# Will this change to a Trainium2 kernel pass its check?

The kernel runs 4 model parts in a row (falcon, t5enc, olmo, t5dec) on the 8 cores of one Trainium2 chip. It is written with Tile and Bass and kept as a source tree under src/, which a build step joins into one file. The check builds it, runs it in the instruction-level simulator with the race detector on, and compares the outputs with a reference. The source before the change passes.

## The change

~~~diff
--- a/src/common/columns.py
+++ b/src/common/columns.py
@@ -41,13 +41,6 @@
     scale = k.put("scale", [P, sums.shape[-1]], F32)
     norms.inverse_root(k, scale[:], sums[:], 1.0 / D, eps, slice(0, P))
     return scale
-def full_scale(k, x, bank, eps):
-    n = x.shape[-1]
-    sq = k.put("squared", [P, KT, n], BF)
-    k.act.activation(out=sq[:], in_=x, func=ACT.Square)
-    out = k.arena.bank(bank, [P, n], F32)
-    accumulate(k, out[:], [(k.consts.ones[:], sq[:, kt, :]) for kt in range(KT)])
-    return root(k, out, eps)
 def scaled(k, out, x, scale, parts=((0, 3), (3, 6), (11, 16), (6, 11))):
     for lo, hi in parts:
         engine = k.pool if hi == KT else k.dve
--- a/src/common/exchange.py
+++ b/src/common/exchange.py
@@ -1,12 +1,16 @@
 from contextlib import contextmanager
-from src.common.dims import BF, CORES, GROUP, KT, OWN, P, SHARE
+from src.common.dims import BF, CORES, GROUP, KT, OWN, P, PAIR, SHARE
+REPEAT = dict(repeat="R p f -> S p R f")
+STACK = dict(repeat="R p f -> S (R p) f")
 class Gathered:
-    def __init__(self, tile):
-        self.tile = tile
+    def __init__(self, tile, blocks=PAIR):
+        self.tile, self.count, self.part = tile, blocks, (tile[:], REPEAT)
+    def _view(self):
+        return self.tile[:].rearrange("p r (k j t) -> p r k j t", k=KT, t=SHARE)
     def moving(self, kt):
-        return self.tile[:].rearrange("p r (k j t) -> p r k j t", k=KT, t=SHARE)[:, :, kt].rearrange("p r j t -> p j r t")
+        return self._view()[:, :, kt].rearrange("p r j t -> p j r t")
     def blocks(self, j):
-        return self.tile[:].rearrange("p r (k j t) -> p r k j t", k=KT, t=SHARE)[:, :, :, j].rearrange("p r k t -> p k r t")
+        return self._view()[:, :, :, j].rearrange("p r k t -> p k r t")
 def travel(k, lane, moves, pattern):
     counted = not k.stage.startswith("d_")
     with k.tc.collective(replica_groups=GROUP, shared_outs=[dst for dst, _ in moves], sems=len(moves) + counted, stream=lane) as cc:
@@ -29,8 +33,6 @@
 OWNERS = dict(rearrange="R (S t) f -> S (R t) f", sizes={"t": SHARE})
 def scatter_rows(k, dst, src):
     travel(k, lane(k), [(dst, src)], OWNERS)
-REPEAT = dict(repeat="R p f -> S p R f")
-STACK = dict(repeat="R p f -> S (R p) f")
 @contextmanager
 def joint(k, parts, key="rows", apart=False):
     counted, n = not k.stage.startswith("d_"), len(parts)
--- a/src/common/plan.py
+++ b/src/common/plan.py
@@ -16,7 +16,7 @@
         offset += int(size * KB)
     return out
 def heads(when, size, offset):
-    return {name: at((offset + i * size * KB, size, when)) for i, name in enumerate(("qt", "kt", "v"))}
+    return {name: at((offset + int(i * size * KB), size, when)) for i, name in enumerate(("qt", "kt", "v"))}
 SPOTS = {
     "ident": always(CONST, 256),
     "sel": always(CONST + 256, 128),
--- a/src/common/publish.py
+++ b/src/common/publish.py
@@ -48,14 +48,17 @@
                     dst = out[block * P : (block + 1) * P, n * WIDE : (n + 1) * WIDE].rearrange("(r t) c -> r t c", t=SHARE)
                     k.sp.dma_start(out=dst, in_=every[:, i, at : at + SHARE, :])
     on_first(k, store)
-def activations(k, x, out, blocks):
+def activations(k, y, out, blocks):
     flips = k.ring(k.banks[-2:])
     for b in blocks:
-        row = k.put(f"orow{b}", [P, D], BF)
+        row, natural = k.put(f"orow{b}", [P, D], BF), k.put("nat", [P, KT, P], BF)
+        for half in range(2):
+            tiles = slice(half * 8, half * 8 + 8)
+            k.copy(natural[:, tiles].rearrange("p k (r t) -> p k r t", r=CORES), y.blocks(b)[:, tiles])
         for half in range(2):
             flat = flips.next([P, KT // 2, P], BF)
             for i in range(KT // 2):
-                k.pe.transpose(out=flat[:, i, :], in_=x[:, half * 8 + i, b * P : (b + 1) * P], identity=k.consts.ident[:])
+                k.pe.transpose(out=flat[:, i, :], in_=natural[:, half * 8 + i, :], identity=k.consts.ident[:])
             k.copy(row[:, half * (D // 2) : (half + 1) * (D // 2)].rearrange("p (k c) -> p k c", c=P), flat[:])
         on_first(k, lambda: k.sp.dma_start(out=out[b * P : (b + 1) * P, :], in_=row[:]))
         yield busy(1.1)
--- a/src/olmo/layer.py
+++ b/src/olmo/layer.py
@@ -4,7 +4,7 @@
 from src.common.parts import OLMO
 from src.common.plan import HIGH
 from src.olmo import attn, mlp, qkv
-def main(k, x, before, vecs, late, later, memory):
+def main(k, x, before, vecs, late, later, memory, gain_next):
     k = k.at("o_in", HIGH, "main")
     xt = yield from as_is(k, x[OLMO.first], OLMO.first)
     k.quiet.remove("t5enc")
@@ -15,6 +15,6 @@
     x1t = yield from attn.steps(k.at("o_attn", HIGH), xt, heads, vecs["g_a2"])
     yield join(before.up)
     yield fork(Side(publish.rows(k, x, OLMO, k.outs[1], "y1_main"), True))
-    y = yield from mlp.steps(k.at("o_mlp", HIGH), x1t, vecs["g_m2"], before, late, later, memory)
+    y = yield from mlp.steps(k.at("o_mlp", HIGH), x1t, vecs["g_m2"], before, late, later, memory, gain_next)
     return y
 
--- a/src/olmo/mlp.py
+++ b/src/olmo/mlp.py
@@ -1,21 +1,24 @@
-from src.common import norms
-from src.common.chains import fork, until
-from src.common.dims import ACT, ALU, BF, CORES, KT, P
+from concourse import bass
+from src.common import flip, norms
+from src.common.chains import busy, fork, idle, until
+from src.common.dims import ACT, ALU, BF, CORES, D, F32, KT, OWN, P, SHARE, WIDE
+from src.common.exchange import Gathered, joint
 from src.common.glu import Glu
 from src.common.partial import keep_in
 from src.common.parts import OLMO
+from src.common.proj import accumulate
 from src.common.stream import Runs
 from src.olmo import config as c
-def steps(k, x1, gain, before, late, later, memory):
+def steps(k, x1, gain, before, late, later, memory, gain_next):
     total = before.x1
     weights = *(Runs(k.stream, f"olmo.{name}", c.RUN) for name in ("w_gate", "w_up")), None
-    normed = norms.Normed(k, total, OLMO, norms.rms_norm, c.EPS, gain, natural=True)
-    mlp = Glu(k, ACT.Silu, c.TILES, lambda q: x1, OLMO, "hid", keep_in(k, total), weights, normed.chains.get)
+    mlp = Glu(k, ACT.Silu, c.TILES, lambda q: x1, OLMO, "hid", keep_in(k, total), weights)
     used = lambda m: m % 2 and k.stream.done(f"olmo.w_gate{m // 2}", f"olmo.w_up{m // 2}")
     for i, step in enumerate(mlp.up(used)):
         yield step
         if i == 1:
             late(k)
+            own = own_tokens(k, x1)
     norms.warm(k)
     memory.start()
     yield fork(memory.chain)
@@ -24,14 +27,36 @@
     k.quiet.append("olmo")
     yield from mlp.down()
     k.stream.done("olmo.w_down")
-    yield until(normed.done(OLMO.first))
-    k.quiet.remove("olmo")
-    return added(k, x1.all(), normed.tiles[OLMO.first])
-def added(k, x1t, ht):
-    y = k.at("d_in").put("xt", [P, KT, c.TOKENS], BF)
-    natural = lambda t, b: t[:, :, b * P : (b + 1) * P].rearrange("p k (r t) -> p k r t", r=CORES)
-    for b in range(c.BLOCKS):
-        for engine, tiles in ((k.dve, slice(0, 12)), (k.pool, slice(12, KT))):
-            engine.tensor_tensor(out=natural(y, b)[:, tiles], in0=natural(x1t, b)[:, tiles], in1=ht.blocks(b)[:, tiles], op=ALU.add)
-    return y
+    there, q = k.at("d_in"), OLMO.first
+    h, y = Gathered(there.put("h", [P, CORES, KT * SHARE], BF), 1), Gathered(there.put("xt", [P, CORES, KT * OWN], BF))
+    with joint(k, [h.part, y.part]) as send:
+        k.quiet.remove("olmo")
+        yield until(mlp.rows.done)
+        xn = k.put("xn", [P, WIDE], BF, skip=q * WIDE * 2)
+        norms.rms_norm(k, total[q], xn, q, c.EPS)
+        yield idle(norms.NORM, True)
+        rows = flip.pair_to_channels(k, xn, q, gain, natural=True)
+        k.dve.tensor_tensor(out=rows[:], in0=rows[:], in1=own[:], op=ALU.add)
+        yield from send_normed(k, rows, gain_next, lambda src: send(0, src))
+        send(1, rows[:].rearrange("p k i -> p (k i)"))
+    yield idle(norms.GATHER - 1.0)
+    return h, y
+def own_tokens(k, x1):
+    own = k.put("last", [P, KT, OWN], BF)
+    view = x1.tile[:].rearrange("p r (m j s) -> p (r m) j s", m=2, s=P)
+    for j in range(c.BLOCKS):
+        k.act.dma_start(out=own[:, :, j * SHARE : (j + 1) * SHARE], in_=view[:, :, j, bass.ds(k.shared["me"] * SHARE, SHARE)], allow_slow_non_contiguous=True)
+    return own
+def send_normed(k, rows, gain, send):
+    x = rows[:, :, 0:SHARE]
+    sq, h, part = k.put("last", [P, KT, SHARE], BF, skip=1024), k.put("last", [P, KT, SHARE], BF, skip=1536), k.put("last", [P, KT, SHARE], F32, skip=2048)
+    k.act.activation(out=sq[:], in_=x, func=ACT.Square)
+    k.dve.tensor_tensor(out=part[:], in0=x, in1=gain[:].unsqueeze(2).to_broadcast([P, KT, SHARE]), op=ALU.mult)
+    yield idle(1.0, True)
+    sums, scale = k.arena.bank(k.banks[2], [P, SHARE], F32), k.put("stat", [P, SHARE], F32, skip=1344)
+    accumulate(k, sums[:], [(k.consts.ones[:], sq[:, kt, :]) for kt in range(KT)])
+    norms.inverse_root(k, scale[:], sums[:], 1.0 / D, c.EPS, slice(0, P))
+    k.dve.tensor_tensor(out=h[:], in0=part[:], in1=scale[:].unsqueeze(1).to_broadcast([P, KT, SHARE]), op=ALU.mult)
+    yield busy(0.5, True)
+    send(h[:].rearrange("p k t -> p (k t)"))
 
--- a/src/olmo/plan.py
+++ b/src/olmo/plan.py
@@ -20,7 +20,7 @@
     "x1own": at((QKV, 1, "o_out o_out")),
     "gate": at((WORK + 36 * KB, 4, "o_mlp o_mlp")),
     "hid": at((QKV, 4, "o_mlp o_mlp")),
-    "ht": at((HT + 8 * KB, 8, "o_mlp o_mlp")),
+    "last": at((QKV + 9 * KB, 3, "o_mlp o_mlp")),
 }
 ATTENTION = AttentionBanks((4, 5), (6,), 7, ())
 
--- a/src/schedule.py
+++ b/src/schedule.py
@@ -62,6 +62,6 @@
     normed, y, tail = yield from falcon.main(k, state, soon, in_qkv, in_falcon, entry)
     y, tail = yield from t5enc.main(k, normed, y, tail, flat, vecs["enc"], in_t5enc)
     kept = memory.Memory(k.at("d_in", LOW))
-    y = yield from olmo.main(k, y, tail, vecs["olmo"], in_olmo, in_decoder, kept)
-    yield from t5dec.main(k, y, vecs["dec"], kept.chain, lambda here, loads: send(here, "t5dec", loads))
+    h, y = yield from olmo.main(k, y, tail, vecs["olmo"], in_olmo, in_decoder, kept, vecs["dec"]["g_a"])
+    yield from t5dec.main(k, h, y, vecs["dec"], kept.chain, lambda here, loads: send(here, "t5dec", loads))
 
--- a/src/t5dec/attn.py
+++ b/src/t5dec/attn.py
@@ -1,24 +1,32 @@
+from concourse import bass
 from src.common import columns
 from src.common.attention import Attention
 from src.common.chains import busy, idle
-from src.common.dims import ALU, BF, F32, HEADS_DIM, KT, P
+from src.common.dims import ALU, BF, CORES, F32, HEADS_DIM, KT, P
 from src.common.exchange import joint
 from src.common.plan import HIGH
 from src.t5dec import config as c
 N = c.TOKENS
-def heads_of(k, name, h, spot, scale):
+def own_tiles(k, spot, y):
+    own = k.put(spot, [P, 2, N], BF)
+    view = y.blocks(0)[:, bass.ds(k.shared["me"] * 2, 2)]
+    for m in range(2):
+        k.act.dma_start(out=own[:, m, :].rearrange("p (r t) -> p r t", r=CORES), in_=view[:, m], allow_slow_non_contiguous=True)
+    return own
+def heads_of(k, name, moving, spot, scale):
     out, banks = k.put(spot, [P, 2, N], BF), k.ring()
     for m in range(2):
         psum = banks.next([P, N], F32)
-        cost = columns.project(k, k.stream.use("t5dec." + name), lambda kt: h[:, kt, :], psum[:], m)
+        cost = columns.project(k, k.stream.use("t5dec." + name), moving, psum[:], m)
         k.dve.tensor_scalar(out=out[:, m, :], in0=psum[:], scalar1=scale, scalar2=None, op0=ALU.mult)
         yield busy(cost)
     return out
-def values(k, h):
-    v, w, out = k.put("v", [P, 1, HEADS_DIM], BF), k.stream.use("t5dec.w_v"), k.ring(HIGH[2:]).next([P, HEADS_DIM], F32)
-    for kt in range(KT):
-        k.pe.matmul(out[:], lhsT=h[:, kt, :], rhs=w.part(kt, 0, HEADS_DIM), start=kt == 0, stop=kt == KT - 1)
-    k.copy(v[:, 0, :], out[:])
+def values(k, moving):
+    vt = yield from heads_of(k, "w_v", moving, "vt", 1.0)
+    v, flat = k.put("v", [P, 1, HEADS_DIM], BF), k.arena.bank(HIGH[3], [P, 2, P], BF)
+    for m in range(2):
+        k.pe.transpose(out=flat[:, m, :], in_=vt[:, m, :], identity=k.consts.ident[:])
+    k.copy(v[:, 0, :].rearrange("p (m t) -> p m t", m=2), flat[:])
     return v
 def attend(k, name, banks, q, keys, v, key_blocks, band, x, x1, gain, late=None):
     mixt, own = k.put("mixt", [P, 2, N], BF), k.put("own", [P, 2, N], BF)
--- a/src/t5dec/layer.py
+++ b/src/t5dec/layer.py
@@ -6,27 +6,19 @@
 from src.t5dec import attn, plan
 from src.t5dec import config as c
 N = c.TOKENS
-def main(k, y, vecs, memories, loads):
-    k = k.at("d_in", HIGH, "main")
-    x = y[:, :, 0:N]
-    x_own = columns.own_tiles(k, "own2", x)
-    h, gains = k.put("h", [P, KT, N], BF), vecs["g_a"][:].unsqueeze(2).to_broadcast([P, KT, N])
-    k.dve.tensor_tensor(out=h[:], in0=x, in1=gains, op=ALU.mult)
-    scale = columns.full_scale(k, x, HIGH[3], c.EPS)
-    yield busy(1.1)
-    columns.scaled(k, h, h, scale)
-    k = k.at("d_self", HIGH)
-    q = yield from attn.heads_of(k, "w_q", h, "qt", c.SCALE)
-    keys = yield from attn.heads_of(k, "w_k", h, "kt", 1.0)
-    v = attn.values(k, h)
-    yield busy(2.1)
+def main(k, h, y, vecs, memories, loads):
+    k = k.at("d_self", HIGH, "main")
+    x_own = attn.own_tiles(k, "own2", y)
+    q = yield from attn.heads_of(k, "w_q", h.moving, "qt", c.SCALE)
+    keys = yield from attn.heads_of(k, "w_k", h.moving, "kt", 1.0)
+    v = yield from attn.values(k, h.moving)
     k.stream.done("t5dec.w_q", "t5dec.w_k", "t5dec.w_v")
     x1 = k.put("own2", [P, 2, N], F32, skip=512)
     h = yield from attn.attend(k, "w_o", plan.ONE_BLOCK, q, keys, v, 1, lambda h, qb: k.consts.causal[:, P:], x_own, x1, vecs["g_c"])
     k.shared["y2"] = Side(publish.activations(k.at("d_cross", LOW), y, k.outs[2], range(2)))
     k.stream.done("t5dec.w_o")
     k = k.at("d_cross", HIGH)
-    q = yield from attn.heads_of(k, "w_cq", h, "qt", c.SCALE)
+    q = yield from attn.heads_of(k, "w_cq", lambda kt: h[:, kt, :], "qt", c.SCALE)
     k.stream.done("t5dec.w_cq")
     yield join(memories)
     loads(k, c.cross_loads(k.ins))
--- a/src/t5dec/plan.py
+++ b/src/t5dec/plan.py
@@ -9,7 +9,9 @@
     "mrow4": at((QKV + 12 * KB, 4, "d_in d_self")),
     "memt": at((WORK + 36 * KB, 4, "d_in d_self")),
     "mkey": at((WORK + 40 * KB, 1, "d_in d_self")),
-    **heads("d_self d_cross", 1, QKV + 9 * KB),
+    **heads("d_self d_cross", 0.5, QKV + 9 * KB),
+    "vt": at((QKV + 10 * KB + 512, 0.5, "d_self d_self")),
+    "nat": at((HT + 8 * KB, 4, "d_cross d_cross")),
     **{name: low + high for (name, low), high in zip(attention("d_self d_self", HT + 8 * KB, 128).items(), attention("d_cross d_cross").values())},
     "xt": at((HT + 24 * KB, 8, "d_in d_mlp")),
     "h": at((WORK + 24 * KB, 4, "d_in d_mlp")),
~~~

## Review

The diff moves the olmo MLP end into a joint exchange and gives src/t5dec/plan.py new spots "vt" and "nat", with "xt" and "h" kept from d_in. From that hunk: which offsets, sizes and stage spans do all the t5dec spots have, and which of them share bytes with "vt", "nat", "xt" or "h"?

~~~text
$ cat -n src/t5dec/plan.py | sed -n '1,60p'
1	from src.common.plan import CROSS, HT, KB, QKV, ROWS, WORK, Y, AttentionBanks, at, attention, heads
2	SPOTS = {
3	    "kc": at((CROSS, 4, "d_in d_mlp")),
4	    "vc": at((CROSS + 4 * KB, 4, "d_in d_mlp")),
5	    "wkv": at((WORK + 8 * KB, 16, "d_in d_self")),
6	    "mrow": at((WORK, 8, "d_in d_self")),
7	    "mrow2": at((WORK + 28 * KB, 8, "d_in d_self")),
8	    "mrow3": at((HT + 16 * KB, 8, "d_in d_self")),
9	    "mrow4": at((QKV + 12 * KB, 4, "d_in d_self")),
10	    "memt": at((WORK + 36 * KB, 4, "d_in d_self")),
11	    "mkey": at((WORK + 40 * KB, 1, "d_in d_self")),
12	    **heads("d_self d_cross", 1, QKV + 9 * KB),
13	    **{name: low + high for (name, low), high in zip(attention("d_self d_self", HT + 8 * KB, 128).items(), attention("d_cross d_cross").values())},
14	    "xt": at((HT + 24 * KB, 8, "d_in d_mlp")),
15	    "h": at((WORK + 24 * KB, 4, "d_in d_mlp")),
16	    "mixf": at((HT, 4, "d_self d_cross")),
17	    "yf": at((HT + 4 * KB, 4, "d_self d_mlp")),
18	    "squared": at((ROWS + 8 * KB, 4, "d_in d_mlp")),
19	    "squares": at((ROWS + 12 * KB, 1, "d_in d_mlp")),
20	    "scale": at((ROWS + 13 * KB, 0.5, "d_in d_mlp")),
21	    "own": at((ROWS + 13 * KB + 512, 1, "d_in d_mlp")),
22	    "own2": at((ROWS + 14 * KB + 512, 1.5, "d_in d_mlp")),
23	    "orow": at((HT + 8 * KB, 4, "d_mlp d_mlp")),
24	    "orow0": at((HT + 16 * KB, 4, "d_cross d_cross")),
25	    "orow1": at((HT + 20 * KB, 4, "d_cross d_cross")),
26	    "gate": at((WORK + 36 * KB, 4, "d_mlp d_mlp")),
27	    "hid": at((QKV, 4, "d_mlp d_mlp")),
28	    "hidf": at((WORK, 12, "d_mlp d_mlp")),
29	    "wco": at((WORK + 28 * KB, 8, "d_cross d_cross")),
30	    "down0": at((WORK + 12 * KB, 8, "d_mlp d_mlp")),
31	    "down1": at((WORK + 28 * KB, 8, "d_mlp d_mlp")),
32	    "down2": at((HT + 12 * KB, 4, "d_mlp d_mlp")),
33	}
34	ONE_BLOCK = AttentionBanks((4, 5), (6,), 7, ())
35	MEMORY = AttentionBanks((4, 0), (6, 2), 7, ())
~~~

The lines showed "xt" at HT+24 KB for 8 KB and "h" at WORK+24 KB for 4 KB, both d_in to d_mlp, "mrow4" at QKV+12 KB, and the d_self attention() starting at HT+8 KB. From the import in line 1: what does attention() place for d_cross by default, what are HT, QKV, WORK and ROWS, and what does a stage span mean?

~~~text
$ cat -n src/common/plan.py | sed -n '1,80p'
1	KB = 1024
2	STAGES = (
3	    "start f_in f_qkv f_attn f_out f_mlp e_in e_qkv e_attn e_out e_mlp "
4	    "o_in o_qkv o_attn o_out o_mlp d_in d_self d_cross d_mlp"
5	).split()
6	CONST, ROWS, CROSS, HT, QKV, WORK, Y, STREAM, TOP = (n * KB for n in (0, 6, 26, 34, 66, 82, 123, 147, 207))
7	def at(*places):
8	    return [(offset, int(size * KB), *when.split()) for offset, size, when in places]
9	def always(offset, size):
10	    return [(offset, size, "start", "d_mlp")]
11	def attention(when, offset=WORK, keys=1024):
12	    sizes = {"s": keys // 128, "p": keys / 256, "pt": keys / 256, "mix": 1, "qpad": 2, "mixt": max(keys / 256, 0.5)}
13	    out = {}
14	    for name, size in sizes.items():
15	        out[name] = at((offset, size, when))
16	        offset += int(size * KB)
17	    return out
18	def heads(when, size, offset):
19	    return {name: at((offset + i * size * KB, size, when)) for i, name in enumerate(("qt", "kt", "v"))}
20	SPOTS = {
21	    "ident": always(CONST, 256),
22	    "sel": always(CONST + 256, 128),
23	    "norm": always(CONST + 384, 512),
24	    "pick": always(CONST + 2304, 128),
25	    "ones": always(CONST + 2432, 256),
26	    "causal": always(CONST + 2688, 512),
27	    "eps": always(CONST + 3200, 32),
28	    "vecs": always(CONST + 3232, 992),
29	    "onesf": always(CONST + 4224, 512),
30	    "stat": always(CONST + 4736, 1408),
31	    "x": at((ROWS, 8, "start d_mlp")),
32	    "xn": at((ROWS + 8 * KB, 4, "start o_mlp")),
33	    "hown": at((ROWS + 12 * KB, 4, "start o_mlp")),
34	    "yrow": at((ROWS + 16 * KB, 4, "start d_mlp")),
35	    "ysend": at((Y + 16 * KB, 8, "start d_mlp")),
36	    "ysend2": at((CROSS, 8, "start e_out")),
37	    "yrecv": at((Y, 16, "f_attn d_mlp")),
38	    "stream": always(STREAM, TOP - STREAM),
39	}
40	def merged(*tables):
41	    spots = {}
42	    for table in tables:
43	        for name, places in table.items():
44	            spots.setdefault(name, []).extend(places)
45	    order = {s: i for i, s in enumerate(STAGES)}
46	    live = [(name, o, o + n, order[a], order[b]) for name, places in spots.items() for o, n, a, b in places]
47	    for i, (name, lo, hi, a, b) in enumerate(live):
48	        assert lo % 32 == 0 and hi <= TOP and a <= b, name
49	        for other, lo2, hi2, a2, b2 in live[:i]:
50	            assert hi <= lo2 or hi2 <= lo or b < a2 or b2 < a, f"{name} and {other} share bytes"
51	    return spots
52	LOW, HIGH = (0, 1, 2, 3), (4, 5, 6, 7)
53	class AttentionBanks:
54	    def __init__(self, scores, probs, mix, proj):
55	        self.scores, self.probs, self.mix, self.proj = scores, probs, mix, proj
~~~

Lines 40-51 of src/common/plan.py refuse overlapping spots with meeting stage spans; d_cross attention lies at WORK, so "nat" does not meet it. Open hazards: early d_in tiles against o_mlp tiles, the joint's semaphore counts, "xn" and "stat" bytes, the own-token reads, the "nat" reuse, bank orders. From the diff's joint(k, [h.part, y.part]): who increments and waits on its semaphores, and what does a Gathered buffer get?

~~~text
$ cat -n src/common/exchange.py | sed -n '1,80p'
1	from contextlib import contextmanager
2	from src.common.dims import BF, CORES, GROUP, KT, OWN, P, SHARE
3	class Gathered:
4	    def __init__(self, tile):
5	        self.tile = tile
6	    def moving(self, kt):
7	        return self.tile[:].rearrange("p r (k j t) -> p r k j t", k=KT, t=SHARE)[:, :, kt].rearrange("p r j t -> p j r t")
8	    def blocks(self, j):
9	        return self.tile[:].rearrange("p r (k j t) -> p r k j t", k=KT, t=SHARE)[:, :, :, j].rearrange("p r k t -> p k r t")
10	def travel(k, lane, moves, pattern):
11	    counted = not k.stage.startswith("d_")
12	    with k.tc.collective(replica_groups=GROUP, shared_outs=[dst for dst, _ in moves], sems=len(moves) + counted, stream=lane) as cc:
13	        left = dict(local_sem=cc.sems[-1]) if counted else {}
14	        incs = [cc.remote_dma_broadcast_einops(dst, src, remote_sem=sem, **pattern, **left) for sem, (dst, src) in zip(cc.sems, moves)]
15	        if counted:
16	            cc.wait_inc(cc.sems[-1], len(moves) * k.pool.remote_dma_broadcast_local_sem_inc, acquire_for_writing=[src for _, src in moves])
17	        for sem, inc, (dst, _) in zip(cc.sems, incs, moves):
18	            cc.wait_inc(sem, inc, acquire=[dst])
19	LANES = 4
20	def lane(k):
21	    k.lanes[0] += 1
22	    return k.channel, k.lanes[0] % LANES
23	def gather_pair(k, spot, skip, hown):
24	    tile = k.put(spot, [P, CORES, KT * OWN], BF, skip)
25	    travel(k, lane(k), [(tile[:], hown[:].rearrange("p k i -> p (k i)"))], REPEAT)
26	    return Gathered(tile)
27	def gather_small(k, dst, src):
28	    travel(k, k.channel, [(dst[:], src)], REPEAT)
29	OWNERS = dict(rearrange="R (S t) f -> S (R t) f", sizes={"t": SHARE})
30	def scatter_rows(k, dst, src):
31	    travel(k, lane(k), [(dst, src)], OWNERS)
32	REPEAT = dict(repeat="R p f -> S p R f")
33	STACK = dict(repeat="R p f -> S (R p) f")
34	@contextmanager
35	def joint(k, parts, key="rows", apart=False):
36	    counted, n = not k.stage.startswith("d_"), len(parts)
37	    k.lanes[0] += 1
38	    k.quiet.append(key)
39	    with k.tc.collective(replica_groups=GROUP, shared_outs=[dst for dst, _ in parts], sems=(1 + counted) * n, stream=(k.channel, key, k.lanes[0] % LANES)) as cc:
40	        def send(j, src):
41	            left = dict(local_sem=cc.sems[n + j]) if counted else {}
42	            inc = cc.remote_dma_broadcast_einops(parts[j][0], src, remote_sem=cc.sems[j], **parts[j][1], **left)
43	            if counted:
44	                cc.wait_inc(cc.sems[n + j], k.pool.remote_dma_broadcast_local_sem_inc, acquire_for_writing=[src], block_collective=apart and j < n - 1)
45	            cc.wait_inc(cc.sems[j], inc, acquire=[parts[j][0]])
46	        yield send
47	    k.quiet.remove(key)
~~~

The joint takes two semaphores per part outside the d_ stages, keys its stream by channel, "rows" and lane, and acquires each destination on the remote count. From the diff's own_tiles, joint and quiet uses: where is shared["me"] set and on which engines, and who else opens a joint or reads quiet?

~~~text
$ grep -rnE '"me"|\bjoint\(|quiet|own_tiles|full_scale|Normed\(|\.rows\b|def copy|def put|"last"|"stat"|skip=|lanes|\.lane\b' src
src/schedule.py:33:    k.shared["me"] = k.act.partition_id()
src/common/flip.py:4:    hown = k.put("hown", [P, KT, OWN], BF, skip=q * KT * OWN * 2)
src/common/heads_out.py:5:    return [k.put("mixt", [P, 2, P], BF, skip=b * 4 * P) for b in range(blocks)]
src/common/heads_out.py:10:        self.rows = PartialRows(k, part, tile, lambda i, q, j: tile(q, j)[:, i, :], w, 2, take, banks, bias, bias_tiles, then)
src/common/heads_out.py:16:            self.running.append(self.rows.groups(self.pairs.pop(0), self.banks))
src/common/partial.py:18:        together = joint(k, [(tile[:], OWNERS) for tile in got]) if k.quiet and k.channel != "tail" else nullcontext()
src/common/partial.py:29:                            yield until(lambda: not k.quiet)
src/common/partial.py:67:    return {q: k.put(spot, [P, WIDE], dtype, skip=q * WIDE * size) for q in pairs}
src/common/publish.py:39:    yield until(lambda: not k.quiet)
src/common/publish.py:63:    flat, mine = k.arena.bank(k.banks[2], [P, 2, P], BF), k.put("own", [P, HEADS_DIM], BF, skip=512)
src/common/arena.py:8:    def put(self, stage, spot, shape, dtype, skip=0):
src/common/inputs.py:14:        tile = self.k.put("vecs", [P, columns], BF, skip=self.used)
src/common/plan.py:30:    "stat": always(CONST + 4736, 1408),
src/common/columns.py:19:        self.tile = k.put("squares", [CORES, n], F32, skip=n * 4)
src/common/columns.py:21:def own_tiles(k, spot, x):
src/common/columns.py:23:    k.act.dma_start(out=own[:], in_=x[:, bass.ds(k.shared["me"] * 2, 2), :])
src/common/columns.py:44:def full_scale(k, x, bank, eps):
src/common/attention.py:9:        self.low, self.total = k.slots("stat", 32, 8, 256), k.slots("stat", 32, 4, 512)
src/common/attention.py:29:        self.pts, self.mixes, self.inverses = k.slots("pt", 2 * most, 2), k.slots("mix", 512, 2), k.slots("stat", 32, 4, 640)
src/common/attention.py:33:            self.pads = [k.put("qpad", [P, self.heads, P], BF, skip=i * 1024) for i in range(2)]
src/common/exchange.py:21:    k.lanes[0] += 1
src/common/exchange.py:22:    return k.channel, k.lanes[0] % LANES
src/common/exchange.py:35:def joint(k, parts, key="rows", apart=False):
src/common/exchange.py:37:    k.lanes[0] += 1
src/common/exchange.py:38:    k.quiet.append(key)
src/common/exchange.py:39:    with k.tc.collective(replica_groups=GROUP, shared_outs=[dst for dst, _ in parts], sems=(1 + counted) * n, stream=(k.channel, key, k.lanes[0] % LANES)) as cc:
src/common/exchange.py:47:    k.quiet.remove(key)
src/common/glu.py:28:        self.rows = PartialRows(self.k, self.part, lambda q, j: self.hid, lhs, self.w_down, self.tiles, self.take, self.banks, then=self.then)
src/common/glu.py:31:            yield from self.rows.groups(q, self.banks)
src/common/glu.py:54:        with joint(k, [(tile[:], REPEAT) for tile in full], "columns") as send:
src/common/glu.py:57:                    hid = k.put("hid", [P, counts[m // 2], n], BF, skip=m * n * 2)
src/common/heads.py:4:        tiles = lambda spot, shape: {q: k.put(spot, shape, BF, skip=q * PAIR * HEADS_DIM * 2) for q in pairs}
src/common/norms.py:18:        self.k, self.part = k, k.put("norm", [P, QUADS, count, width], F32, skip=128 * q)
src/common/norms.py:19:        self.both = k.put("norm", [P, count, 2], F32, skip=128 * q + 96 * count)
src/common/norms.py:59:        xn = k.put("xn", [P, WIDE], BF, skip=q * WIDE * 2)
src/common/norms.py:65:            yield until(lambda: not k.quiet)
src/common/kernel.py:10:        self.arena, self.turns, self.lanes = Arena(sbuf, psum, spots), [0], [0]
src/common/kernel.py:12:        self.quiet = []
src/common/kernel.py:25:    def put(self, spot, shape, dtype, skip=0):
src/common/kernel.py:27:    def slots(self, spot, size, count, skip=0):
(76 lines in all)
~~~

The act engine sets shared["me"] at src/schedule.py:33, partial.py:18 opens another joint when quiet is filled outside the "tail" channel, partial.py:29 and norms.py:65 wait for quiet; the list was cut at 40 of 76 lines. From partial.py in that result: does the olmo down exchange close its joint before the new one opens, who writes total, and can mlp.rows.done ever hold while quiet holds "olmo" or "rows"?

~~~text
$ cat -n src/common/partial.py | sed -n '1,80p'
1	from contextlib import nullcontext
2	from src.common.chains import Side, busy, fork, idle, until
3	from src.common.dims import ALU, BANK, BF, D, F32, OWN, P, PAIR, QUADS, WIDE
4	from src.common.exchange import OWNERS, joint, scatter_rows
5	from src.common.pipeline import Evacuation, Group, chain, side_by_side
6	from src.common.proj import COLUMN
7	BANKS = D // BANK
8	FLIGHT, EVACUATION = 7.0, 4.0
9	class PartialRows:
10	    def __init__(self, k, part, held, lhs, w, k_tiles, take, banks, bias=None, bias_tiles=(), then=None):
11	        self.k, self.part, self.held, self.lhs, self.w, self.k_tiles, self.take, self.bias = k, part, held, lhs, w, k_tiles, take, bias
12	        self.banks, self.left, self.constants, self.then = banks, len(part.pairs), [k.consts.sel, *bias_tiles], then
13	    def groups(self, q, banks):
14	        k = self.k
15	        yield until(lambda: k.free)
16	        place = k.free.pop(0)
17	        got = [k.receives.take(place + j * D * 2, [P, D], BF) for j in range(PAIR)]
18	        together = joint(k, [(tile[:], OWNERS) for tile in got]) if k.quiet and k.channel != "tail" else nullcontext()
19	        with together as send:
20	            for j in range(PAIR):
21	                yield until(lambda: k.sends)
22	                spot, skip = room = k.sends.pop(0)
23	                piece, per = k.put(spot, [P, D], BF, skip), min(len(banks.places), 2)
24	                cost = per * self.k_tiles * BANK * COLUMN
25	                for n in range(0, BANKS, per):
26	                    k.pipeline.run(k, [self._group(q, j, m, banks, piece) for m in range(n, n + per)])
27	                    if n + per == BANKS:
28	                        if k.channel == "tail":
29	                            yield until(lambda: not k.quiet)
30	                        send(j, piece[:]) if send else scatter_rows(k, got[j][:], piece[:])
31	                        k.sends.append(room)
32	                        wait = cost + k.wire.send(FLIGHT) + EVACUATION
33	                        if j == PAIR - 1:
34	                            yield fork(Side(self._sums(q, got, place, wait), True))
35	                    yield busy(cost)
36	    def _group(self, q, j, n, banks, piece):
37	        cols, out = slice(n * BANK, (n + 1) * BANK), banks.next([P, BANK], F32)
38	        pairs = [(self.lhs(i, q, j), self.w.part(i, cols.start, cols.stop)) for i in range(self.k_tiles)]
39	        reads = [self.held(q, j), *(self.w.of(i, cols.start) for i in range(self.k_tiles))]
40	        return Group(out, chain(out[:], pairs), reads, self.k.copier(piece, piece[:, cols], out[:]))
41	    def _sums(self, q, got, place, wait):
42	        k = self.k
43	        yield idle(k.wait(wait), True)
44	        out = self.banks.next([P, WIDE], F32)
45	        term = lambda j: lambda n: (k.consts.sel[:, j, :], got[j][:, n * WIDE : (n + 1) * WIDE])
46	        terms = [term(j) for j in range(PAIR)] + [self.bias] * (self.bias is not None)
47	        outs = [out[n * OWN : (n + 1) * OWN, :] for n in range(QUADS)]
48	        k.pipeline.run(k, [Group(out, side_by_side(outs, terms), [*got, *self.constants], self.take(q, out))])
49	        k.free.append(place)
50	        self.left -= 1
51	        yield busy(len(terms) * WIDE * COLUMN, True)
52	        if self.then:
53	            yield fork(self.then(q))
54	    def done(self):
55	        return self.left == 0
56	    def run(self, banks):
57	        for q in self.part.pairs:
58	            yield from self.groups(q, banks)
59	def keep_in(k, outs):
60	    return lambda q, psum: k.copier(outs[q], outs[q][:], psum[:])
61	def add_to(k, xs, outs):
62	    def take(q, psum):
63	        emit = lambda: k.dve.tensor_tensor(out=outs[q][:], in0=psum[:], in1=xs[q][:], op=ALU.add)
64	        return Evacuation("dve", emit, [getattr(xs[q], "tile", xs[q]), outs[q]])
65	    return take
66	def rows_of(k, spot, dtype, pairs, size):
67	    return {q: k.put(spot, [P, WIDE], dtype, skip=q * WIDE * size) for q in pairs}
~~~

partial.py:17-35 closes each down joint inside groups(), the sums run as a forked Side that waits for no quiet, so mlp.rows.done can hold while the new joint is open. Open: early release of o_mlp bytes by the d_in puts. From kernel.py:10 Arena: how does put place a tile, also where an older live tile lies on the same bytes?

~~~text
$ cat -n src/common/arena.py | sed -n '1,60p'
1	from src.common import plan
2	class Arena:
3	    def __init__(self, sbuf, psum, spots):
4	        self.sbuf, self.psum, self.spots, self.count = sbuf, psum, spots, 0
5	    def _name(self, spot):
6	        self.count += 1
7	        return f"{spot}_{self.count}"
8	    def put(self, stage, spot, shape, dtype, skip=0):
9	        at = plan.STAGES.index(stage)
10	        for offset, size, a, b in self.spots[spot]:
11	            if plan.STAGES.index(a) <= at <= plan.STAGES.index(b):
12	                break
13	        else:
14	            raise ValueError(f"{spot} is not live in {stage}")
15	        columns = size_of(dtype)
16	        for n in shape[1:]:
17	            columns *= n
18	        assert skip + columns <= size, f"{spot}: {shape} at {skip} takes more than {size} bytes"
19	        return self.sbuf.tile(list(shape), dtype, name=self._name(spot), offset=offset + skip)
20	    def bank(self, bank, shape, dtype):
21	        return self.psum.tile(list(shape), dtype, name=self._name("bank"), offset=bank * 2 * plan.KB)
22	class Ring:
23	    def __init__(self, take, places):
24	        self.take, self.places, self.turn = take, places, 0
25	    def next(self, shape, dtype):
26	        place = self.places[self.turn % len(self.places)]
27	        self.turn += 1
28	        return self.take(place, shape, dtype)
29	def size_of(dtype):
30	    return {"float32": 4, "bfloat16": 2, "int32": 4}[str(dtype).split(".")[-1]]
~~~

arena.py:8-19 places every tile at a fixed offset in one sbuf pool, and "nat", put in a forked Side, lies at HT+8 KB, where "orow" of d_mlp lies too; what the library does to the older tile was not shown. From the hunk on src/t5dec/layer.py: is the "y2" Side joined before d_mlp tiles are put?

~~~text
$ cat -n src/t5dec/layer.py | sed -n '1,70p'
1	from src.common import columns, norms, publish
2	from src.common.chains import Side, busy, fork, join
3	from src.common.dims import ACT, ALU, BF, F32, KT, P
4	from src.common.glu import WideGlu
5	from src.common.plan import HIGH, LOW
6	from src.t5dec import attn, plan
7	from src.t5dec import config as c
8	N = c.TOKENS
9	def main(k, y, vecs, memories, loads):
10	    k = k.at("d_in", HIGH, "main")
11	    x = y[:, :, 0:N]
12	    x_own = columns.own_tiles(k, "own2", x)
13	    h, gains = k.put("h", [P, KT, N], BF), vecs["g_a"][:].unsqueeze(2).to_broadcast([P, KT, N])
14	    k.dve.tensor_tensor(out=h[:], in0=x, in1=gains, op=ALU.mult)
15	    scale = columns.full_scale(k, x, HIGH[3], c.EPS)
16	    yield busy(1.1)
17	    columns.scaled(k, h, h, scale)
18	    k = k.at("d_self", HIGH)
19	    q = yield from attn.heads_of(k, "w_q", h, "qt", c.SCALE)
20	    keys = yield from attn.heads_of(k, "w_k", h, "kt", 1.0)
21	    v = attn.values(k, h)
22	    yield busy(2.1)
23	    k.stream.done("t5dec.w_q", "t5dec.w_k", "t5dec.w_v")
24	    x1 = k.put("own2", [P, 2, N], F32, skip=512)
25	    h = yield from attn.attend(k, "w_o", plan.ONE_BLOCK, q, keys, v, 1, lambda h, qb: k.consts.causal[:, P:], x_own, x1, vecs["g_c"])
26	    k.shared["y2"] = Side(publish.activations(k.at("d_cross", LOW), y, k.outs[2], range(2)))
27	    k.stream.done("t5dec.w_o")
28	    k = k.at("d_cross", HIGH)
29	    q = yield from attn.heads_of(k, "w_cq", h, "qt", c.SCALE)
30	    k.stream.done("t5dec.w_cq")
31	    yield join(memories)
32	    loads(k, c.cross_loads(k.ins))
33	    yield fork(k.shared["y2"])
34	    behind = lambda: loads(k.at("d_mlp"), c.late_loads(k.ins, (0, 2)))
35	    h = yield from attn.attend(k, "w_co", plan.MEMORY, q, k.shared["kc"], k.shared["vc"], c.MEMORY // P, None, x1, x1, vecs["g_m"], behind)
36	    norms.warm_gelu(k)
37	    k.stream.done("t5dec.w_co")
38	    loads(k.at("d_mlp"), c.late_loads(k.ins, (1,)))
39	    k = k.at("d_mlp", HIGH)
40	    use = k.stream.use
41	    w_down = lambda i, r, j: use(f"t5dec.w_down{i}").tiles[0][:, r, j, :]
42	    places = [("hidf", 0), ("hidf", 4096), ("hidf", 8192)]
43	    mlp = WideGlu(k, ACT.Gelu_apprx_tanh, c.TILES, h, use("t5dec.w_gate"), use("t5dec.w_up"), w_down, places)
44	    yield from mlp.up()
45	    outs = [k.arena.bank(bank, [P, N], F32) for bank in HIGH[:2]]
46	    yield from mlp.down([out[:] for out in outs], slice(0, N))
47	    own = k.put("own", [P, 2, N], BF)
48	    for m in range(2):
49	        k.dve.tensor_tensor(out=own[:, m, :], in0=outs[m][:], in1=x1[:, m, :], op=ALU.add)
50	    publish.own_columns(k, own, k.outs[3])
~~~

layer.py:33 forks "y2" at d_cross after the d_self attention; "nat" ends at HT+12 KB where "down2" begins, and no join of y2 stood in those lines, so "orow" stays to be weighed. From the diff's "last" at QKV+9 KB and "h"/"xt" put during o_mlp: which spots lie at QKV or are live in o_mlp?

~~~text
$ grep -rnE 'QKV( |,|\)|\+)|o_mlp"|d_mlp"|\.stage\b|"orow"' src
src/common/publish.py:67:    row = k.put("orow", [P, CORES, HEADS_DIM], BF)
src/common/plan.py:4:    "o_in o_qkv o_attn o_out o_mlp d_in d_self d_cross d_mlp"
src/common/plan.py:6:CONST, ROWS, CROSS, HT, QKV, WORK, Y, STREAM, TOP = (n * KB for n in (0, 6, 26, 34, 66, 82, 123, 147, 207))
src/common/plan.py:10:    return [(offset, size, "start", "d_mlp")]
src/common/plan.py:31:    "x": at((ROWS, 8, "start d_mlp")),
src/common/plan.py:32:    "xn": at((ROWS + 8 * KB, 4, "start o_mlp")),
src/common/plan.py:33:    "hown": at((ROWS + 12 * KB, 4, "start o_mlp")),
src/common/plan.py:34:    "yrow": at((ROWS + 16 * KB, 4, "start d_mlp")),
src/common/plan.py:35:    "ysend": at((Y + 16 * KB, 8, "start d_mlp")),
src/common/plan.py:37:    "yrecv": at((Y, 16, "f_attn d_mlp")),
src/common/exchange.py:11:    counted = not k.stage.startswith("d_")
src/common/exchange.py:36:    counted, n = not k.stage.startswith("d_"), len(parts)
src/common/kernel.py:15:        self.stage, self.banks, self.channel = "start", None, None
src/common/kernel.py:21:        here.stage, here.banks, here.channel = stage, banks or self.banks, channel or self.channel
src/common/kernel.py:26:        return self.arena.put(self.stage, spot, shape, dtype, skip)
src/t5dec/layer.py:34:    behind = lambda: loads(k.at("d_mlp"), c.late_loads(k.ins, (0, 2)))
src/t5dec/layer.py:38:    loads(k.at("d_mlp"), c.late_loads(k.ins, (1,)))
src/t5dec/layer.py:39:    k = k.at("d_mlp", HIGH)
src/t5dec/plan.py:1:from src.common.plan import CROSS, HT, KB, QKV, ROWS, WORK, Y, AttentionBanks, at, attention, heads
src/t5dec/plan.py:3:    "kc": at((CROSS, 4, "d_in d_mlp")),
src/t5dec/plan.py:4:    "vc": at((CROSS + 4 * KB, 4, "d_in d_mlp")),
src/t5dec/plan.py:9:    "mrow4": at((QKV + 12 * KB, 4, "d_in d_self")),
src/t5dec/plan.py:12:    **heads("d_self d_cross", 1, QKV + 9 * KB),
src/t5dec/plan.py:14:    "xt": at((HT + 24 * KB, 8, "d_in d_mlp")),
src/t5dec/plan.py:15:    "h": at((WORK + 24 * KB, 4, "d_in d_mlp")),
src/t5dec/plan.py:17:    "yf": at((HT + 4 * KB, 4, "d_self d_mlp")),
src/t5dec/plan.py:18:    "squared": at((ROWS + 8 * KB, 4, "d_in d_mlp")),
src/t5dec/plan.py:19:    "squares": at((ROWS + 12 * KB, 1, "d_in d_mlp")),
src/t5dec/plan.py:20:    "scale": at((ROWS + 13 * KB, 0.5, "d_in d_mlp")),
src/t5dec/plan.py:21:    "own": at((ROWS + 13 * KB + 512, 1, "d_in d_mlp")),
src/t5dec/plan.py:22:    "own2": at((ROWS + 14 * KB + 512, 1.5, "d_in d_mlp")),
src/t5dec/plan.py:23:    "orow": at((HT + 8 * KB, 4, "d_mlp d_mlp")),
src/t5dec/plan.py:26:    "gate": at((WORK + 36 * KB, 4, "d_mlp d_mlp")),
src/t5dec/plan.py:27:    "hid": at((QKV, 4, "d_mlp d_mlp")),
src/t5dec/plan.py:28:    "hidf": at((WORK, 12, "d_mlp d_mlp")),
src/t5dec/plan.py:30:    "down0": at((WORK + 12 * KB, 8, "d_mlp d_mlp")),
src/t5dec/plan.py:31:    "down1": at((WORK + 28 * KB, 8, "d_mlp d_mlp")),
src/t5dec/plan.py:32:    "down2": at((HT + 12 * KB, 4, "d_mlp d_mlp")),
src/olmo/layer.py:18:    y = yield from mlp.steps(k.at("o_mlp", HIGH), x1t, vecs["g_m2"], before, late, later, memory)
src/olmo/plan.py:1:from src.common.plan import CROSS, HT, KB, QKV, WORK, AttentionBanks, at, attention, heads
(65 lines in all)
~~~

publish.py:67 puts "orow" in own_columns, which layer.py:50 calls at the end; t5dec "mrow4" starts at QKV+12 KB, where "last" ends, but the list was cut before the olmo spots. From the diff's src/olmo/plan.py hunk: which olmo spots lie at QKV+9 KB in o_mlp, where is the olmo x1 tile that own_tokens reads, and what lies under "h" and "xt"?

~~~text
$ cat -n src/olmo/plan.py | sed -n '1,30p'
1	from src.common.plan import CROSS, HT, KB, QKV, WORK, AttentionBanks, at, attention, heads
2	SPOTS = {
3	    "early": at((WORK, 24, "e_mlp o_qkv"), (WORK + 8 * KB, 16, "o_mlp o_mlp")),
4	    "cross": at((CROSS, 8, "e_mlp o_out")),
5	    "extra": at((WORK + 28 * KB, 8, "o_out o_mlp")),
6	    **heads("o_qkv o_attn", 1, QKV + 9 * KB),
7	    "rope": at((WORK + 24 * KB, 8, "o_in o_qkv")),
8	    "turned": at((WORK + 32 * KB, 4, "o_qkv o_qkv")),
9	    "spin": at((QKV + 12 * KB, 4, "o_qkv o_qkv")),
10	    "junk": at((QKV, 1, "o_qkv o_qkv")),
11	    **attention("o_attn o_attn", WORK, 256),
12	    "xt": at((HT + 24 * KB, 8, "o_in o_mlp")),
13	    "mixf": at((WORK + 8 * KB, 8, "o_attn o_out")),
14	    "x1t": at((HT, 8, "o_attn d_in")),
15	    "squared": at((QKV + 9 * KB, 4, "o_out o_out")),
16	    "squares": at((QKV + 13 * KB, 2, "o_attn o_out")),
17	    "scale": at((QKV + 15 * KB, 1, "o_out o_out")),
18	    "xown": at((QKV + KB, 1, "o_qkv o_out")),
19	    "own": at((QKV + 2 * KB, 2, "o_out o_out")),
20	    "x1own": at((QKV, 1, "o_out o_out")),
21	    "gate": at((WORK + 36 * KB, 4, "o_mlp o_mlp")),
22	    "hid": at((QKV, 4, "o_mlp o_mlp")),
23	    "ht": at((HT + 8 * KB, 8, "o_mlp o_mlp")),
24	}
25	ATTENTION = AttentionBanks((4, 5), (6,), 7, ())
~~~

"x1t" lies at HT for 8 KB from o_attn to d_in; no olmo o_mlp spot meets "last" at QKV+9 to 12 KB or "h" at WORK+24 to 28 KB, and olmo "xt" lies under the new "xt", whose last reader is unread. From own_tokens and the heads_of hunk: is the x1 tile laid out as (r, m, j, s), and does columns.project accept the four-axis moving view?

~~~text
$ cat -n src/common/columns.py | sed -n '1,80p'
1	from concourse import bass
2	from src.common import norms
3	from src.common.dims import ACT, ALU, BF, CORES, D, F32, KT, P
4	from src.common.exchange import REPEAT, STACK
5	from src.common.proj import COLUMN, accumulate
6	FLIGHT, HALF, SMALL = 7.5, 6.5, 5.0
7	class Wide:
8	    def __init__(self, k, spot, n):
9	        self.tile, self.n = k.put(spot, [P, CORES, 2 * n], BF), n
10	        self.part = self.tile[:], REPEAT
11	    def moving(self, kt):
12	        return self.tile[:, kt // 2, kt % 2 * self.n : (kt % 2 + 1) * self.n]
13	    def all(self):
14	        return self.tile[:].rearrange("p r (m t) -> p (r m) t", m=2)
15	def flat(own):
16	    return own.rearrange("p m t -> p (m t)")
17	class Squares:
18	    def __init__(self, k, n):
19	        self.tile = k.put("squares", [CORES, n], F32, skip=n * 4)
20	        self.part = self.tile[:], STACK
21	def own_tiles(k, spot, x):
22	    own = k.put(spot, [P, 2, x.shape[-1]], BF)
23	    k.act.dma_start(out=own[:], in_=x[:, bass.ds(k.shared["me"] * 2, 2), :])
24	    return own
25	def project(k, w, moving, out, m):
26	    accumulate(k, out, [(w.part(kt, m * P, (m + 1) * P), moving(kt)) for kt in range(KT)])
27	    return KT * out.shape[-1] * COLUMN
28	def own_squares(k, x, bank):
29	    n = x.shape[-1]
30	    sq = k.put("squared", [P, 2, n], BF)
31	    k.act.activation(out=sq[:], in_=x, func=ACT.Square)
32	    out, row = k.arena.bank(bank, [1, n], F32), k.put("squares", [1, n], F32)
33	    accumulate(k, out[:], [(k.consts.ones[:, 0:1], sq[:, m, :]) for m in range(2)])
34	    k.dve.tensor_copy(row[:], out[:])
35	    return row[:]
36	def spread_scale(k, squares, bank, eps):
37	    out = k.arena.bank(bank, [P, squares.tile.shape[-1]], F32)
38	    k.pe.matmul(out[:], lhsT=k.consts.onesf[0:CORES, :], rhs=squares.tile[:], start=True, stop=True)
39	    return root(k, out, eps)
40	def root(k, sums, eps):
41	    scale = k.put("scale", [P, sums.shape[-1]], F32)
42	    norms.inverse_root(k, scale[:], sums[:], 1.0 / D, eps, slice(0, P))
43	    return scale
44	def full_scale(k, x, bank, eps):
45	    n = x.shape[-1]
46	    sq = k.put("squared", [P, KT, n], BF)
47	    k.act.activation(out=sq[:], in_=x, func=ACT.Square)
48	    out = k.arena.bank(bank, [P, n], F32)
49	    accumulate(k, out[:], [(k.consts.ones[:], sq[:, kt, :]) for kt in range(KT)])
50	    return root(k, out, eps)
51	def scaled(k, out, x, scale, parts=((0, 3), (3, 6), (11, 16), (6, 11))):
52	    for lo, hi in parts:
53	        engine = k.pool if hi == KT else k.dve
54	        view = scale[:].unsqueeze(1).to_broadcast([P, hi - lo, scale.shape[-1]])
55	        engine.tensor_tensor(out=out[:, lo:hi, :], in0=x[:, lo:hi, :], in1=view, op=ALU.mult)
~~~

columns.py:9-14 gives x1 the (r, m, t) order that own_tokens splits with m=2 and s=P, and project only multiplies moving(kt) into psum, so its views agree if olmo TOKENS is two blocks. From the hunk that replaces Normed in src/olmo/mlp.py: how did the old chain call rms_norm and flip, which bytes of "stat" and "norm" do they put, and does inverse_root fit?

~~~text
$ cat -n src/common/norms.py | sed -n '1,80p'
1	from concourse import mybir
2	from src.common import flip
3	from src.common.chains import Side, busy, idle, until
4	from src.common.dims import ACT, ALU, BF, D, F32, OWN, P, QUADS, WIDE
5	from src.common.exchange import gather_pair
6	from src.common.proj import in_order
7	FREE = mybir.AxisListType.X
8	NORM, GATHER = 6.0, 9.0
9	def inverse_root(k, out, in_, scale, eps, rows):
10	    k.act.activation(out=out, in_=in_, func=ACT.Ln, bias=k.consts.eps_of(eps, rows), scale=scale)
11	    k.act.activation(out=out, in_=out, func=ACT.Exp, scale=-0.5)
12	def warm(k):
13	    k.act.preload_act_table_set("natural_log_exp_and_others")
14	def warm_gelu(k):
15	    k.act.preload_act_table_set("gelu_apprx_tanh_and_others")
16	class Sums:
17	    def __init__(self, k, q, width, count=1):
18	        self.k, self.part = k, k.put("norm", [P, QUADS, count, width], F32, skip=128 * q)
19	        self.both = k.put("norm", [P, count, 2], F32, skip=128 * q + 96 * count)
20	    def gather(self):
21	        for n in range(1, QUADS):
22	            self.k.dve.tensor_copy(self.part[0:OWN, n], self.part[n * OWN : (n + 1) * OWN, 0])
23	    def of(self, j):
24	        return self.part[0:OWN, :, j, :]
25	    def spread(self, columns):
26	        for n in range(1, QUADS):
27	            self.k.dve.tensor_copy(self.both[n * OWN : (n + 1) * OWN, :, columns], self.both[0:OWN, :, columns])
28	def layer_norms(k, xs, xns, eps):
29	    first, count = min(xs), len(xs)
30	    sums = Sums(k, first, 6, count)
31	    both, rows = sums.both, slice(0, OWN)
32	    for j, q in enumerate(xs):
33	        k.dve.bn_stats(out=sums.part[:, 0, j, :], in_=xs[q][:])
34	    sums.gather()
35	    for j in range(count):
36	        k.dve.bn_aggr(out=both[rows, j, 0:2], in_=sums.of(j))
37	    inverse_root(k, both[rows, :, 1], both[rows, :, 1], 1.0, eps, rows)
38	    sums.spread(slice(0, 2))
39	    for j, q in enumerate(xs):
40	        k.dve.tensor_scalar(out=xns[q][:], in0=xs[q][:], scalar1=both[:, j, 0:1], scalar2=both[:, j, 1:2], op0=ALU.subtract, op1=ALU.mult)
41	def layer_norm(k, x, xn, q, eps):
42	    layer_norms(k, {q: x}, {q: xn}, eps)
43	def rms_norm(k, x, xn, q, eps):
44	    sums = Sums(k, q, 1)
45	    both, rows = sums.both, slice(0, OWN)
46	    k.act.activation(out=xn[:], in_=x[:], func=ACT.Square, accum_out=sums.part[:, 0, 0, :])
47	    sums.gather()
48	    k.dve.reduce_sum(both[rows, 0, 0:1], sums.of(0).rearrange("p n w -> p (n w)"), axis=FREE)
49	    inverse_root(k, both[rows, 0, 1:2], both[rows, 0, 0:1], 1.0 / D, eps, rows)
50	    sums.spread(slice(1, 2))
51	    k.dve.tensor_scalar(out=xn[:], in0=x[:], scalar1=both[:, 0, 1:2], scalar2=None, op0=ALU.mult)
52	class Normed:
53	    def __init__(self, k, xs, part, norm, eps, gain, bias=None, spot="ht", natural=False, flight=GATHER):
54	        self.k, self.xs, self.part, self.norm, self.eps, self.gain, self.bias = k, xs, part, norm, eps, gain, bias
55	        self.spot, self.natural, self.flight = spot, natural, flight
56	        self.chains, self.tiles = {q: Side(self._steps(q), True) for q in part.pairs}, {}
57	    def _steps(self, q):
58	        k = self.k
59	        xn = k.put("xn", [P, WIDE], BF, skip=q * WIDE * 2)
60	        self.norm(k, self.xs[q], xn, q, self.eps)
61	        yield idle(k.wait(NORM), True)
62	        hown = flip.pair_to_channels(k, xn, q, self.gain, self.bias, self.natural)
63	        yield busy(0.4, True)
64	        if k.channel == "tail":
65	            yield until(lambda: not k.quiet)
66	        self.tiles[q] = gather_pair(k, self.spot, (q - self.part.first) * 8192, hown)
67	        yield idle(k.wire.send(self.flight) + 2.0, True)
68	    def done(self, q):
69	        return lambda: self.chains[q].done
70	def as_is(k, x, q):
71	    hown = flip.pair_to_channels(k, x, q, natural=True)
72	    yield busy(0.4)
73	    ht = gather_pair(k, "ht", 0, hown)
74	    yield idle(k.wire.send(GATHER))
75	    return in_order(k, ht)
~~~

norms.py:43-67 shows the old chain with the same rms_norm and flip arguments, then a 0.4 yield before gather_pair; Sums uses "norm" only, and inverse_root puts no tile. partial.py:48-53 counts left down before its yield. From pipeline.run there and pair_to_channels in the diff: where is an evacuation emitted, and what order does natural give?

~~~text
$ grep -rnE 'def pair_to|hown|natural|\.emit|def run\(|[eE]vacuation\(|for (group|g|e|evacuation|one) in|emit\(\)|transpose\(|flush|\.out\b' src/common
src/common/flip.py:2:def pair_to_channels(k, xn, q, gain=None, bias=None, natural=False, bank=-1):
src/common/flip.py:4:    hown = k.put("hown", [P, KT, OWN], BF, skip=q * KT * OWN * 2)
src/common/flip.py:5:    source = xn[:].rearrange("r (b p) -> r b p" if natural else "r (p b) -> r b p", b=per)
src/common/flip.py:8:        k.pe.transpose(out=flat[:, b, :], in_=source[:, b, :], identity=k.consts.ident[:])
src/common/flip.py:10:    out, in_ = hown[:].rearrange("p (n b) i -> p n b i", b=per), flat[:].rearrange("p b (n i) -> p n b i", n=QUADS)
src/common/flip.py:17:    return hown
src/common/heads_out.py:37:    def flush(self, banks):
src/common/partial.py:56:    def run(self, banks):
src/common/partial.py:64:        return Evacuation("dve", emit, [getattr(xs[q], "tile", xs[q]), outs[q]])
src/common/publish.py:36:            emit()
src/common/publish.py:58:                k.pe.transpose(out=flat[:, i, :], in_=x[:, half * 8 + i, b * P : (b + 1) * P], identity=k.consts.ident[:])
src/common/publish.py:65:        k.pe.transpose(out=flat[:, m, :], in_=own[:, m, :], identity=k.consts.ident[:])
src/common/inputs.py:8:    def load(self, layer, names, natural=False):
src/common/inputs.py:9:        return {name: self._one(f"{layer}_{name}", natural) for name in names.split()}
src/common/inputs.py:10:    def _one(self, name, natural):
src/common/inputs.py:16:        if n == D and not natural:
src/common/plan.py:33:    "hown": at((ROWS + 12 * KB, 4, "start o_mlp")),
src/common/attention.py:30:        self.shifts, self.probs, self.ready, self.total, self.out, self.mixed = {}, {}, {}, {}, {}, []
src/common/attention.py:82:            k.pe.transpose(out=flat[:, j, :], in_=p[:, j * P : (j + 1) * P], identity=k.consts.ident[:])
src/common/attention.py:88:            self.out[qb] = k.arena.bank(self.mix_bank, [P, 2 * HEADS_DIM], F32)
src/common/attention.py:89:        out = self.out[qb][:, 0:HEADS_DIM]
src/common/attention.py:100:        flat = self.out.pop(qb)[:, HEADS_DIM : HEADS_DIM + P].bitcast(BF).rearrange("p (m t) -> p m t", m=2)
src/common/attention.py:102:            k.pe.transpose(out=flat[:, m, :], in_=mix[:, m * P : (m + 1) * P], identity=k.consts.ident[:])
src/common/exchange.py:23:def gather_pair(k, spot, skip, hown):
src/common/exchange.py:25:    travel(k, lane(k), [(tile[:], hown[:].rearrange("p k i -> p (k i)"))], REPEAT)
src/common/glu.py:21:                for group in opened_pair(k, self.func, both, m, ht.moving, ht.tile, self.banks, opened, self.hid, slice(at, at + n)):
src/common/glu.py:41:        Group(gate, chain(gate[:], pairs(weights[0])), reads(weights[0]), Evacuation("act", opens, [opened])),
src/common/glu.py:42:        Group(up, chain(up[:], pairs(weights[1])), reads(weights[1]), Evacuation("dve", joins, [opened, hid], behind="act")),
src/common/chains.py:26:    def run(self, steps):
src/common/heads.py:17:                k.pe.transpose(out=flat[:, j, m * P : (m + 1) * P], in_=self.vt[q][:, m, j * P : (j + 1) * P], identity=k.consts.ident[:])
src/common/pipeline.py:3:        self.engine, self.emit, self.tiles, self.behind = engine, emit, tiles, behind
src/common/pipeline.py:14:    def run(self, k, groups):
src/common/pipeline.py:21:            for group in groups:
src/common/pipeline.py:30:                mark(evacuation.engine, evacuation.emit(), [group.bank, *evacuation.tiles])
src/common/norms.py:13:    k.act.preload_act_table_set("natural_log_exp_and_others")
src/common/norms.py:53:    def __init__(self, k, xs, part, norm, eps, gain, bias=None, spot="ht", natural=False, flight=GATHER):
src/common/norms.py:55:        self.spot, self.natural, self.flight = spot, natural, flight
src/common/norms.py:62:        hown = flip.pair_to_channels(k, xn, q, self.gain, self.bias, self.natural)
src/common/norms.py:66:        self.tiles[q] = gather_pair(k, self.spot, (q - self.part.first) * 8192, hown)
src/common/norms.py:71:    hown = flip.pair_to_channels(k, x, q, natural=True)
(43 lines in all)
~~~

pipeline.py:30 calls evacuation.emit() inside run; whether one run can leave it for a later run was not shown. flip.py:5-10 gives natural channel order in hown. Bytes, joint counts and layouts close on the lines read; memory's chain during the open joint, the library's release rule and the y2 end stay open. Does the changed kernel pass the check?

## Verdict

1. The change replaces the gather of normed rows and a local addition by own-row addition, own-row normalisation and one joint sending "h" and "xt"; values are transposed and "y2" copies through "nat".
2. Bytes: merged (common/plan.py:45-51) refuses meeting spans. "nat" ends at HT+12 KB, where "down2" (t5dec/plan.py:32) starts; d_cross attention lies at WORK. "last" ends at QKV+12 KB, where "mrow4" starts; olmo/plan.py has no o_mlp spot under it. "x1t" at HT stays until d_in. "stat" at skip 1344 plus 64 bytes ends at 1408.
3. Semaphores: joint (exchange.py:36-45) gives each of two parts a remote and a local count in o_mlp; the local wait guards rewriting the source, the remote wait acquires the destination.
4. Waits: partial.py:41-53 finishes the sums without a quiet wait, so the open joint does not block rows.done.
5. Values: Wide (columns.py:9-14) matches own_tokens; flip.py:5-10 keeps natural order, as the old addition did; norms.py:43-51 is called unchanged.
6. Open: memory's chain while the joint is open, deferral in pipeline.py, the last reader of olmo "xt", and the end of "y2" before "orow". The weightiest is the open joint, where a cycle is possible; partial.py and glu.py:54 also keep joints open across yields, which does not close it. Passing is likely.

Forecast: passes.

## The check

~~~text
tile_stack_falcon_t5_olmo_t5dec_b.py: 51 modules, 1960 lines
Relative error of output 0 in the simulator: 5.224e-03
Relative error of output 1 in the simulator: 6.656e-03
Relative error of output 2 in the simulator: 7.688e-03
Relative error of output 3 in the simulator: 8.652e-03
1 passed
~~~

## What the pass rests on

The kernel passed, with output 3 at 8.652e-03. In src/olmo/mlp.py the diff puts rms_norm(total) behind until(mlp.rows.done), and _sums in partial.py:41-53 emits the write of total and lowers left. From until, idle and fork in that hunk: how does the chain runner order a main chain and a forked Side, so would main reach rms_norm first without that line?

~~~text
$ cat -n src/common/chains.py | sed -n '1,80p'
1	def busy(us, small=False):
2	    return "busy", us, small
3	def idle(us, small=False):
4	    return "idle", us, small
5	def until(test):
6	    return "until", test, False
7	def fork(side):
8	    return "fork", side, False
9	def join(side):
10	    return "join", side, False
11	class Side:
12	    def __init__(self, steps, small=False):
13	        self.steps, self.small = steps, small
14	        self.ready, self.done, self.test, self.urgent = 0.0, False, always, False
15	def always():
16	    return True
17	class Wire:
18	    def __init__(self, driver):
19	        self.driver, self.free = driver, 0.0
20	    def send(self, us):
21	        self.free = max(self.free, self.driver.now) + us
22	        return self.free - self.driver.now
23	class Driver:
24	    def __init__(self):
25	        self.now, self.chains, self.lost = 0.0, [], 0.0
26	    def run(self, steps):
27	        self.chains.append(Side(steps))
28	        while live := [c for c in self.chains if not c.done]:
29	            live = [c for c in live if c.test()]
30	            ready = [c for c in live if c.ready <= self.now]
31	            if ready:
32	                self._advance(min(ready, key=lambda c: (not c.small, not c.urgent)))
33	            else:
34	                soonest = min(c.ready for c in live)
35	                self.lost, self.now = self.lost + soonest - self.now, soonest
36	    def _advance(self, chain):
37	        chain.test = always
38	        try:
39	            what, value, small = next(chain.steps)
40	        except StopIteration:
41	            chain.done = True
42	            return
43	        if what in ("busy", "idle"):
44	            chain.small = small
45	        if what == "busy":
46	            self.now += value
47	        elif what == "idle":
48	            chain.ready = self.now + value
49	        elif what == "until":
50	            chain.test = value
51	        elif what == "fork":
52	            value.ready = self.now
53	            self.chains.append(value)
54	        else:
55	            chain.test, value.urgent = (lambda: value.done), True
56	            if value not in self.chains:
57	                self.chains.append(value)
~~~

From the diff's src/olmo/mlp.py hunk: which lines stand between mlp.down() and rms_norm, does the wait occur once, and is total the tile before.x1 that was set earlier?

~~~text
$ cat -n src/olmo/mlp.py | sed -n '1,62p'
1	from concourse import bass
2	from src.common import flip, norms
3	from src.common.chains import busy, fork, idle, until
4	from src.common.dims import ACT, ALU, BF, CORES, D, F32, KT, OWN, P, SHARE, WIDE
5	from src.common.exchange import Gathered, joint
6	from src.common.glu import Glu
7	from src.common.partial import keep_in
8	from src.common.parts import OLMO
9	from src.common.proj import accumulate
10	from src.common.stream import Runs
11	from src.olmo import config as c
12	def steps(k, x1, gain, before, late, later, memory, gain_next):
13	    total = before.x1
14	    weights = *(Runs(k.stream, f"olmo.{name}", c.RUN) for name in ("w_gate", "w_up")), None
15	    mlp = Glu(k, ACT.Silu, c.TILES, lambda q: x1, OLMO, "hid", keep_in(k, total), weights)
16	    used = lambda m: m % 2 and k.stream.done(f"olmo.w_gate{m // 2}", f"olmo.w_up{m // 2}")
17	    for i, step in enumerate(mlp.up(used)):
18	        yield step
19	        if i == 1:
20	            late(k)
21	            own = own_tokens(k, x1)
22	    norms.warm(k)
23	    memory.start()
24	    yield fork(memory.chain)
25	    later(k)
26	    mlp.w_down = k.stream.use("olmo.w_down")
27	    k.quiet.append("olmo")
28	    yield from mlp.down()
29	    k.stream.done("olmo.w_down")
30	    there, q = k.at("d_in"), OLMO.first
31	    h, y = Gathered(there.put("h", [P, CORES, KT * SHARE], BF), 1), Gathered(there.put("xt", [P, CORES, KT * OWN], BF))
32	    with joint(k, [h.part, y.part]) as send:
33	        k.quiet.remove("olmo")
34	        yield until(mlp.rows.done)
35	        xn = k.put("xn", [P, WIDE], BF, skip=q * WIDE * 2)
36	        norms.rms_norm(k, total[q], xn, q, c.EPS)
37	        yield idle(norms.NORM, True)
38	        rows = flip.pair_to_channels(k, xn, q, gain, natural=True)
39	        k.dve.tensor_tensor(out=rows[:], in0=rows[:], in1=own[:], op=ALU.add)
40	        yield from send_normed(k, rows, gain_next, lambda src: send(0, src))
41	        send(1, rows[:].rearrange("p k i -> p (k i)"))
42	    yield idle(norms.GATHER - 1.0)
43	    return h, y
44	def own_tokens(k, x1):
45	    own = k.put("last", [P, KT, OWN], BF)
46	    view = x1.tile[:].rearrange("p r (m j s) -> p (r m) j s", m=2, s=P)
47	    for j in range(c.BLOCKS):
48	        k.act.dma_start(out=own[:, :, j * SHARE : (j + 1) * SHARE], in_=view[:, :, j, bass.ds(k.shared["me"] * SHARE, SHARE)], allow_slow_non_contiguous=True)
49	    return own
50	def send_normed(k, rows, gain, send):
51	    x = rows[:, :, 0:SHARE]
52	    sq, h, part = k.put("last", [P, KT, SHARE], BF, skip=1024), k.put("last", [P, KT, SHARE], BF, skip=1536), k.put("last", [P, KT, SHARE], F32, skip=2048)
53	    k.act.activation(out=sq[:], in_=x, func=ACT.Square)
54	    k.dve.tensor_tensor(out=part[:], in0=x, in1=gain[:].unsqueeze(2).to_broadcast([P, KT, SHARE]), op=ALU.mult)
55	    yield idle(1.0, True)
56	    sums, scale = k.arena.bank(k.banks[2], [P, SHARE], F32), k.put("stat", [P, SHARE], F32, skip=1344)
57	    accumulate(k, sums[:], [(k.consts.ones[:], sq[:, kt, :]) for kt in range(KT)])
58	    norms.inverse_root(k, scale[:], sums[:], 1.0 / D, c.EPS, slice(0, P))
59	    k.dve.tensor_tensor(out=h[:], in0=part[:], in1=scale[:].unsqueeze(1).to_broadcast([P, KT, SHARE]), op=ALU.mult)
60	    yield busy(0.5, True)
61	    send(h[:].rearrange("p k t -> p (k t)"))
~~~

chains.py:28-48 runs a forked Side only when its ready time has come, and mlp.py:34 is the single line between mlp.down() and rms_norm(total[q]) that waits for the sums. From before.x1 in mlp.py:13: who puts and writes total[OLMO.first] before?

~~~text
$ grep -rnE 'x1\b.*=|\.x1|rows_of|def wait|OLMO|first =|return.*wait|self\.x1' src
src/main.py:3:from src.olmo.config import SHARDS as OLMO
src/main.py:7:    return {**FALCON, **T5ENC, **OLMO, **T5DEC}
src/common/parts.py:7:        self.pairs, self.first = range(first, last), first
src/common/parts.py:13:OLMO = Part(0, 1)
src/common/partial.py:66:def rows_of(k, spot, dtype, pairs, size):
src/common/kernel.py:23:    def wait(self, us):
src/t5dec/layer.py:16:    x1 = k.put("own2", [P, 2, N], F32, skip=512)
src/t5dec/layer.py:41:        k.dve.tensor_tensor(out=own[:, m, :], in0=outs[m][:], in1=x1[:, m, :], op=ALU.add)
src/t5dec/attn.py:31:def attend(k, name, banks, q, keys, v, key_blocks, band, x, x1, gain, late=None):
src/t5dec/attn.py:44:            k.dve.tensor_tensor(out=x1[:, m, :], in0=out[:], in1=x[:, m, :], op=ALU.add)
src/t5dec/attn.py:45:            k.dve.tensor_scalar(out=own[:, m, :], in0=x1[:, m, :], scalar1=gain[:, m : m + 1], scalar2=None, op0=ALU.mult)
src/olmo/layer.py:4:from src.common.parts import OLMO
src/olmo/layer.py:9:    xt = yield from as_is(k, x[OLMO.first], OLMO.first)
src/olmo/layer.py:17:    yield fork(Side(publish.rows(k, x, OLMO, k.outs[1], "y1_main"), True))
src/olmo/mlp.py:8:from src.common.parts import OLMO
src/olmo/mlp.py:13:    total = before.x1
src/olmo/mlp.py:15:    mlp = Glu(k, ACT.Silu, c.TILES, lambda q: x1, OLMO, "hid", keep_in(k, total), weights)
src/olmo/mlp.py:30:    there, q = k.at("d_in"), OLMO.first
src/olmo/mlp.py:46:    view = x1.tile[:].rearrange("p r (m j s) -> p (r m) j s", m=2, s=P)
src/olmo/attn.py:6:from src.common.parts import OLMO
src/olmo/attn.py:16:    mixed, every, x1 = columns.Wide(k, "mixf", n), columns.Squares(k, n), columns.Wide(k, "x1t", n)
src/olmo/attn.py:18:        yield from heads.steps(OLMO.blocks)
src/falcon/layer.py:6:from src.common.partial import rows_of
src/falcon/layer.py:18:    s.heads, first = Heads(k, range(4)), FALCON_MAIN.first
src/falcon/layer.py:26:    s.mixt, s.x1 = mixed_blocks(k, c.BLOCKS), rows_of(k, "x", F32, range(4), 4)
src/falcon/layer.py:27:    s.y = rows_of(k, "yrow", BF, range(4), 2)
src/falcon/layer.py:28:    normed = norms.Normed(k.at("f_out", HIGH), s.x1, FALCON_MAIN, norms.layer_norm, c.EPS, s.vecs["g_m"], s.vecs["b_m"])
src/falcon/layer.py:29:    normed2 = norms.Normed(k.at("f_out", HIGH, "tail"), s.x1, FALCON_TAIL, norms.layer_norm, c.EPS, s.vecs["g_m"], s.vecs["b_m"], "ht2")
src/falcon/mlp.py:27:    rows = PartialRows(k, part, lambda q, j: hid, lhs, w_down, TILES, add_to(k, s.x1, s.y), banks, *s.bias(k, 1), then)
src/falcon/attn.py:25:    out = HeadsOut(k, part, s.mixt, k.stream.use("falcon.w_o"), add_to(k, s.x, s.x1), k.ring(banks.proj), *s.bias(k, 0), then)
src/falcon/enter.py:5:from src.common.partial import rows_of
src/falcon/enter.py:25:    xns = rows_of(k, "xn", BF, s.x, 2)
src/t5enc/tail.py:9:        self.x1 = s.x1
src/t5enc/tail.py:10:        self.normed = norms.Normed(k.at("e_out", LOW, "tail"), s.x1, ENC_TAIL, norms.rms_norm, c.EPS, s.vecs["g_m"], None, "ht2")
src/t5enc/layer.py:6:from src.common.partial import rows_of
src/t5enc/layer.py:23:    s.mixt, s.x1 = mixed_blocks(k, c.BLOCKS), rows_of(k, "x", F32, ENC.pairs, 4)
src/t5enc/layer.py:24:    s.y = rows_of(k, "yrow", BF, ENC.pairs, 2)
src/t5enc/layer.py:25:    normed = norms.Normed(k.at("e_out", HIGH), s.x1, ENC_MAIN, norms.rms_norm, c.EPS, vecs["g_m"])
src/t5enc/mlp.py:8:    return Glu(k, ACT.Gelu_apprx_tanh, c.OWN_HIDDEN // P, normed.tiles.get, normed.part, spot, add_to(k, s.x1, s.y), weights, then, normed.done)
src/t5enc/attn.py:10:    out = HeadsOut(k, part, s.mixt, k.stream.use("t5enc.w_o"), add_to(k, s.x, s.x1), k.ring(banks.proj), then=then)
~~~

t5enc/layer.py:23 puts x1 as rows of "x" for ENC pairs and t5enc/attn.py:10 sums attention into it; tail.py:9 hands that on, and OLMO.first is 0, so total[0] likely holds T5 encoder residual rows before the olmo sums. The body of k.wait at kernel.py:23 was not shown. From that result: does k.wait keep the full idle time in the main channel?

~~~text
$ cat -n src/common/kernel.py | sed -n '5,45p'
5	class Kernel:
6	    def __init__(self, tc, ins, outs, sbuf, psum, spots, wire):
7	        self.wire = wire
8	        self.tc, self.nc, self.ins, self.outs = tc, tc.nc, ins, outs
9	        self.pe, self.act, self.dve, self.pool, self.sp = tc.nc.tensor, tc.nc.scalar, tc.nc.vector, tc.nc.gpsimd, tc.nc.sync
10	        self.arena, self.turns, self.lanes = Arena(sbuf, psum, spots), [0], [0]
11	        self.shared = {}
12	        self.quiet = []
13	        self.sends = []
14	        self.free = []
15	        self.stage, self.banks, self.channel = "start", None, None
16	        self.consts = self.vectors = self.receives = None
17	        self.pipeline = Pipeline(self)
18	        self.stream = Stream(self.at("start"), self.sp)
19	    def at(self, stage, banks=None, channel=None):
20	        here = copy.copy(self)
21	        here.stage, here.banks, here.channel = stage, banks or self.banks, channel or self.channel
22	        return here
23	    def wait(self, us):
24	        return us * (1.0 if self.channel == "tail" else 1.0)
25	    def put(self, spot, shape, dtype, skip=0):
26	        return self.arena.put(self.stage, spot, shape, dtype, skip)
27	    def slots(self, spot, size, count, skip=0):
28	        return Ring(lambda at, shape, dtype: self.put(spot, shape, dtype, at), [skip + i * size for i in range(count)])
29	    def ring(self, banks=None):
30	        return Ring(self.arena.bank, banks or self.banks)
31	    def turn(self, n=2):
32	        self.turns[0] += 1
33	        return self.turns[0] % n
34	    def copier(self, tile, out, in_):
35	        if self.turn():
36	            return Evacuation("dve", lambda: self.dve.tensor_copy(out, in_), [tile])
37	        return Evacuation("act", lambda: self.act.copy(out, in_), [tile])
38	    def copy(self, out, in_):
39	        if self.turn():
40	            self.dve.tensor_copy(out, in_)
41	        else:
42	            self.act.copy(out, in_)
~~~

kernel.py:23-24 returns the full time, so the sums Side idles at least FLIGHT 7.0 plus EVACUATION 4.0 beyond its cost (partial.py:32, 43), while main pays only that cost. Line 34 of mlp.py is thus likely what puts the sums before the norm in program order. Without it, does the kernel build and give wrong values?

yield until(mlp.rows.done) at src/olmo/mlp.py:34 keeps main from emitting rms_norm(total[q]) before the forked _sums Side has emitted the matmul and the copy into total[q]. Without it, the norm is likely emitted first and should read the older contents of the same tile, likely the T5 encoder residual rows that src/t5enc/attn.py:10 summed into x1. Tile then orders the copy after that read, so likely no race or uninitialized read is reported, and the outputs that depend on the olmo layer should carry wrong values.

~~~diff
--- a/src/olmo/mlp.py
+++ b/src/olmo/mlp.py
@@ -31,7 +31,6 @@
     h, y = Gathered(there.put("h", [P, CORES, KT * SHARE], BF), 1), Gathered(there.put("xt", [P, CORES, KT * OWN], BF))
     with joint(k, [h.part, y.part]) as send:
         k.quiet.remove("olmo")
-        yield until(mlp.rows.done)
         xn = k.put("xn", [P, WIDE], BF, skip=q * WIDE * 2)
         norms.rms_norm(k, total[q], xn, q, c.EPS)
         yield idle(norms.NORM, True)
~~~

Wrong values are likely: the build and the run should finish, outputs 0 and 1 should stay near their earlier errors, and output 2 should exceed the tolerance because the olmo norm likely takes the stale T5 encoder rows.

~~~text
tile_stack_falcon_t5_olmo_t5dec_b.py: 51 modules, 1959 lines
Relative error of output 0 in the simulator: 5.224e-03
Relative error of output 1 in the simulator: 6.656e-03
Relative error of output 2 in the simulator: 6.173e-01
Relative error of output 3 in the simulator: 5.963e-01
E   AssertionError: relative error 6.172659e-01 > 2e-2 in output 2
E   assert 0.6172658635728931 < 0.02
1 failed
~~~

## Why

In src/olmo/mlp.py, the main chain opens the joint for h and xt and then yields until(mlp.rows.done). The forked _sums Side in src/common/partial.py runs the group whose evacuation copies into total[q], then lowers left; only after that does main emit rms_norm(total[q]). With the until line removed, the kernel built and ran, outputs 0 and 1 kept their errors, and output 2 failed at 6.173e-01. That the norm then read T5 encoder residual rows is likely, since before.x1 is the same tile, but no run printed its contents. The runs do not isolate the "last", "nat" and "vt" placements or the joint's semaphores.

To carry away: in both passing versions the norm of total was emitted after the sums, through the fork in _sums before the change and through until after it, and the version without that order failed on values.

Read before the verdict: src/t5dec/plan.py:1-60, src/common/plan.py:1-80, src/common/exchange.py:1-80, src/common/partial.py:1-80, src/common/arena.py:1-60, src/t5dec/layer.py:1-70, src/olmo/plan.py:1-30, src/common/columns.py:1-80, src/common/norms.py:1-80.
